# Will this change to a Trainium2 kernel pass its check?

The kernel runs 4 model parts in a row (moonenc, mixerb, ret350, qwenmoe) on the 8 cores of one Trainium2 chip. It is written with Tile and Bass and kept as a source tree under src/, which a build step joins into one file. The check builds it, runs it in the instruction-level simulator with the race detector on, and compares the outputs with a reference. The source before the change passes.

## The change

~~~diff
--- /dev/null
+++ b/src/common/early.py
@@ -0,0 +1,7 @@
+def take(k, reads=(), writes=()):
+    pool = k.nc.gpsimd
+    if reads:
+        pool.keepalive_nop([pool.lower_ap(x) for x in reads])
+    if writes:
+        pool.clobber_nop([pool.lower_ap(x) for x in writes])
+
--- a/src/mixerb/channels.py
+++ b/src/mixerb/channels.py
@@ -89,6 +89,6 @@
     mm.then_inc(s.pe, 1)
     nc.scalar.wait_ge(s.pe, pe + 1)
     nc.scalar.copy(t["y1"], ps).then_inc(s.act, 1)
-    done[s.pe, pe + 1] = [t["y1T"], t["y1U"], k.c["ident"], a.pairs[1][:]]
+    done[s.pe, pe + 1] = [t["y1U"], k.c["ident"], a.pairs[1][:]]
     done[s.act, act + 1] = [t["y1"], a.pairs[1][:]]
 
--- a/src/mixerb/run.py
+++ b/src/mixerb/run.py
@@ -1,4 +1,4 @@
-from src.common import exchange
+from src.common import early, exchange
 from src.mixerb import channels, load, tokens
 def prepare(k, t):
     load.owner_order(k, t)
@@ -9,6 +9,7 @@
     exchange.scatter(k, "chans", t["z_all"], t["z"], "R p (S c) -> S p R c")
 def up(k, t, done):
     channels.normed(k, k.ticks[2], t, done)
+    early.take(k, [t[n] for n in ("w_c0up", "w_c0down", "b_c0up", "b_c0down")], [t[n] for n in ("x2a", "x2b", "mhid", "y1T")])
     channels.up(k, k.ticks[0], k.ticks[2], t, done)
 def down(k, t, done):
     channels.down(k, k.ticks[1], k.ticks[0], t, done)
--- a/src/ret350/head.py
+++ b/src/ret350/head.py
@@ -17,19 +17,18 @@
         for b in range(NB):
             mm = nc.tensor.matmul(qps[:, j, 0:Q], parity(t["rw_q"], j)[:, b], t["hq"][:, b, :], start=b == 0, stop=b == NB - 1)
     mm.then_inc(s.pe, 1)
-    norms(k, s, t, vps[3])
     for c, ps in enumerate(vps):
-        if c == 3:
-            nc.tensor.wait_ge(s.dve, 12)
         for b in range(NB):
             lhs = t["hk"][:, b, c * 128 : c * 128 + 128]
             mm = nc.tensor.matmul(ps, lhs, t["rw_v"][:, b, :], start=b == 0, stop=b == NB - 1)
         mm.then_inc(s.pe, 1)
-        nc.scalar.wait_ge(s.pe, 4 + c)
+        nc.scalar.wait_ge(s.pe, 3 + c)
         nc.scalar.copy(t["vv"][:, c, :], ps).then_inc(s.act, 1)
-    turn(nc, s, t, kps, t["k2"], "k", TOKENS, 1, 12)
-    turn(nc, s, t, qps, t["q2"], "q", Q, 2, 18)
-    nc.tensor.wait_ge(s.dve, 24)
+    turn(nc, s, t, kps, t["k2"], "k", TOKENS, 1, 10)
+    turn(nc, s, t, qps, t["q2"], "q", Q, 2, 16)
+    nc.tensor.wait_ge(s.act, 3)
+    norms(k, s, t, vps[2])
+    nc.tensor.wait_ge(s.dve, 22)
     for c in range(4):
         ps = kps[:, c // 2, (c % 2) * Q : (c % 2) * Q + Q]
         for j in range(2):
@@ -42,6 +41,7 @@
             lhs = t["hq"][:, b, u * 128 : u * 128 + 128]
             mm = nc.tensor.matmul(qps[:, u, :], lhs, t["rw_g"][:, b, :], start=b == 0, stop=b == NB - 1)
         mm.then_inc(s.pe, 1)
+    nc.vector.wait_ge(s.dve, 23)
     for c in range(4):
         nc.vector.wait_ge(s.pe, 8 + c // 2)
         ps = kps[:, c // 2, (c % 2) * Q : (c % 2) * Q + Q]
@@ -57,11 +57,10 @@
     done[s.act, 4] = [t["vv"], a.pairs[0][:]]
     done[s.act, 6] = [t["th"], t["qrs"], a.pairs[2][:]]
     done[s.pool, 1] = [t["qms"], t["qrs"], k.c["minus_half"]]
-    done[s.pe, 3] = [t["ms_all"], t["msq"], k.c["ones32"]]
-    done[s.pe, 7] = [t["rw_v"], a.pairs[3][:], a.pairs[0][:]]
+    done[s.pe, 7] = [t["ms_all"], t["msq"], k.c["ones32"], t["rw_v"], a.pairs[3][:], a.pairs[0][:]]
     done[s.pe, 9] = [t["k2"], t["q2"], a.pairs[1][:]]
     done[s.pe, 11] = [*(t[n] for n in ("rw_k", "rw_q", "rw_g", "hk", "hq")), a.pairs[2][:]]
-    done[s.dve, 12] = [*(t[n] for n in ("hr_all", "ms_all", "msq", "qms")), k.c["cols"], a.pairs[0][:]]
+    done[s.dve, 24] = [*(t[n] for n in ("hr_all", "ms_all", "msq", "qms")), k.c["cols"], a.pairs[0][:]]
     tables = ("cos_k", "sin_k", "cos_q", "sin_q", "fade")
     done[s.dve, 28] = [*(t[n] for n in ("hk", "hq", "k2", "q2", "ta", "tb", "rp", "inv_k", *tables)), a.pairs[1][:]]
     done[s.dve, 30] = [t["sg"], t["th"], a.pairs[2][:]]
@@ -94,10 +93,10 @@
         lhs = t["msq"][:, u * 128 : u * 128 + 128]
         mm = nc.tensor.matmul(ps[:, 4 + u : 5 + u], lhs, one, start=False, stop=True, skip_group_check=True)
     mm.then_inc(s.pe, 1)
-    nc.vector.wait_ge(s.pe, 3)
+    nc.vector.wait_ge(s.pe, 7)
     nc.vector.reciprocal(t["inv_k"], ps[:, 0:4]).then_inc(s.dve, 1)
     nc.vector.tensor_scalar(t["qms"], ps[:, 4:6], 4.0, None, op0=ALU.mult).then_inc(s.dve, 1)
-    nc.gpsimd.wait_ge(s.dve, 12)
+    nc.gpsimd.wait_ge(s.dve, 24)
     norm.power(k, s, t["qrs"], t["qms"])
 def parity(w, j):
     return w.rearrange("p b (n two) -> p b two n", two=2)[:, :, j, :]
--- a/src/ret350/rows.py
+++ b/src/ret350/rows.py
@@ -13,5 +13,5 @@
     nc.vector.wait_ge(s.pe, pe + 1)
     nc.vector.tensor_scalar(t["ms"], ps, 1 / WIDTH, EPS_RMS, op0=ALU.mult, op1=ALU.add).then_inc(s.dve, 1)
     done[s.pe, pe + 1] = [t["sq"], k.c["ones"], a.pairs[0][:]]
-    done[s.dve, dve + 2] = [y1T, t["sq"], t["ms"], a.pairs[0][:]]
+    done[s.dve, dve + 2] = [t["sq"], t["ms"], a.pairs[0][:]]
 
~~~

## Review

The first question is how src/ret350/head.py orders the matmuls, the vector work and the done table before the change, as most edits fall there.

~~~text
$ cat -n src/ret350/head.py | sed -n '1,80p'
1	from concourse import bass
2	from src.common import columns, norm
3	from src.common.types import ACT, ALU
4	from src.ret350.config import NB, OWN, Q, TOKENS
5	def emit(k, s, t, done):
6	    nc, a = k.nc, k.arena
7	    kps, qps = a.bank(1), a.bank(2)
8	    vps = [a.bank(3, 0), a.bank(3, 1), a.bank(0, 0), a.bank(0, 1)]
9	    spread(k, s, t)
10	    for b in range(NB):
11	        nc.tensor.wait_ge(s.dve, b + 1)
12	        for j in range(2):
13	            mm = nc.tensor.matmul(kps[:, j, :], parity(t["rw_k"], j)[:, b], t["hk"][:, b, :], start=b == 0, stop=b == NB - 1)
14	    mm.then_inc(s.pe, 1)
15	    nc.tensor.wait_ge(s.dve, 8)
16	    for j in range(2):
17	        for b in range(NB):
18	            mm = nc.tensor.matmul(qps[:, j, 0:Q], parity(t["rw_q"], j)[:, b], t["hq"][:, b, :], start=b == 0, stop=b == NB - 1)
19	    mm.then_inc(s.pe, 1)
20	    norms(k, s, t, vps[3])
21	    for c, ps in enumerate(vps):
22	        if c == 3:
23	            nc.tensor.wait_ge(s.dve, 12)
24	        for b in range(NB):
25	            lhs = t["hk"][:, b, c * 128 : c * 128 + 128]
26	            mm = nc.tensor.matmul(ps, lhs, t["rw_v"][:, b, :], start=b == 0, stop=b == NB - 1)
27	        mm.then_inc(s.pe, 1)
28	        nc.scalar.wait_ge(s.pe, 4 + c)
29	        nc.scalar.copy(t["vv"][:, c, :], ps).then_inc(s.act, 1)
30	    turn(nc, s, t, kps, t["k2"], "k", TOKENS, 1, 12)
31	    turn(nc, s, t, qps, t["q2"], "q", Q, 2, 18)
32	    nc.tensor.wait_ge(s.dve, 24)
33	    for c in range(4):
34	        ps = kps[:, c // 2, (c % 2) * Q : (c % 2) * Q + Q]
35	        for j in range(2):
36	            lhs = t["k2"][:, j, c * 128 : c * 128 + 128]
37	            mm = nc.tensor.matmul(ps, lhs, t["q2"][:, j, :], start=c % 2 == 0 and j == 0, stop=j == 1, skip_group_check=True)
38	        if c % 2 == 1:
39	            mm.then_inc(s.pe, 1)
40	    for u in range(2):
41	        for b in range(NB):
42	            lhs = t["hq"][:, b, u * 128 : u * 128 + 128]
43	            mm = nc.tensor.matmul(qps[:, u, :], lhs, t["rw_g"][:, b, :], start=b == 0, stop=b == NB - 1)
44	        mm.then_inc(s.pe, 1)
45	    for c in range(4):
46	        nc.vector.wait_ge(s.pe, 8 + c // 2)
47	        ps = kps[:, c // 2, (c % 2) * Q : (c % 2) * Q + Q]
48	        out, inv = t["rp"][:, c, :], t["inv_k"][:, c : c + 1]
49	        nc.vector.scalar_tensor_tensor(out, ps, inv, t["fade"][:, c, :], op0=ALU.mult, op1=ALU.mult).then_inc(s.dve, 1)
50	    for u in range(2):
51	        nc.scalar.wait_ge(s.pe, 10 + u)
52	        nc.scalar.wait_ge(s.pool, 1)
53	        nc.scalar.activation(t["th"][:, u, :], qps[:, u, :], ACT.Tanh, scale=t["qrs"][:, u : u + 1]).then_inc(s.act, 1)
54	        nc.vector.wait_ge(s.act, 5 + u)
55	        nc.vector.scalar_tensor_tensor(t["sg"][:, u, :], t["th"][:, u, :], 1.0, qps[:, u, :], op0=ALU.add, op1=ALU.mult).then_inc(s.dve, 1)
56	    done[s.act, 2] = [a.pairs[3][:]]
57	    done[s.act, 4] = [t["vv"], a.pairs[0][:]]
58	    done[s.act, 6] = [t["th"], t["qrs"], a.pairs[2][:]]
59	    done[s.pool, 1] = [t["qms"], t["qrs"], k.c["minus_half"]]
60	    done[s.pe, 3] = [t["ms_all"], t["msq"], k.c["ones32"]]
61	    done[s.pe, 7] = [t["rw_v"], a.pairs[3][:], a.pairs[0][:]]
62	    done[s.pe, 9] = [t["k2"], t["q2"], a.pairs[1][:]]
63	    done[s.pe, 11] = [*(t[n] for n in ("rw_k", "rw_q", "rw_g", "hk", "hq")), a.pairs[2][:]]
64	    done[s.dve, 12] = [*(t[n] for n in ("hr_all", "ms_all", "msq", "qms")), k.c["cols"], a.pairs[0][:]]
65	    tables = ("cos_k", "sin_k", "cos_q", "sin_q", "fade")
66	    done[s.dve, 28] = [*(t[n] for n in ("hk", "hq", "k2", "q2", "ta", "tb", "rp", "inv_k", *tables)), a.pairs[1][:]]
67	    done[s.dve, 30] = [t["sg"], t["th"], a.pairs[2][:]]
68	def spread(k, s, t):
69	    nc, gain = k.nc, columns.of(k, "r_a")
70	    src = t["hr_all"].rearrange("p r (b g) -> p b r g", b=NB)
71	    for b in range(NB):
72	        dst = t["hk"][:, b].rearrange("p (r g) -> p r g", g=OWN)
73	        if b < 2:
74	            nc.vector.tensor_copy(dst, src[:, b]).then_inc(s.dve, 1)
75	        else:
76	            nc.vector.tensor_scalar(dst, src[:, b], gain[:, b : b + 1], None, op0=ALU.mult).then_inc(s.dve, 1)
77	    by_core = t["hk"].rearrange("p b (r g) -> p b r g", g=OWN)
78	    dst = t["hq"].rearrange("p b (u r i) -> p u b r i", u=2, i=16)
79	    nc.vector.wait_ge(s.dve, NB)
80	    for u in range(2):
~~~

This asks what the remainder of src/ret350/head.py holds: the body of norms, turn and parity, with the semaphores each increments.

~~~text
$ cat -n src/ret350/head.py | sed -n '66,140p'
66	    done[s.dve, 28] = [*(t[n] for n in ("hk", "hq", "k2", "q2", "ta", "tb", "rp", "inv_k", *tables)), a.pairs[1][:]]
67	    done[s.dve, 30] = [t["sg"], t["th"], a.pairs[2][:]]
68	def spread(k, s, t):
69	    nc, gain = k.nc, columns.of(k, "r_a")
70	    src = t["hr_all"].rearrange("p r (b g) -> p b r g", b=NB)
71	    for b in range(NB):
72	        dst = t["hk"][:, b].rearrange("p (r g) -> p r g", g=OWN)
73	        if b < 2:
74	            nc.vector.tensor_copy(dst, src[:, b]).then_inc(s.dve, 1)
75	        else:
76	            nc.vector.tensor_scalar(dst, src[:, b], gain[:, b : b + 1], None, op0=ALU.mult).then_inc(s.dve, 1)
77	    by_core = t["hk"].rearrange("p b (r g) -> p b r g", g=OWN)
78	    dst = t["hq"].rearrange("p b (u r i) -> p u b r i", u=2, i=16)
79	    nc.vector.wait_ge(s.dve, NB)
80	    for u in range(2):
81	        at = bass.ds(k.half * 32 + 16 * u, 16)
82	        nc.vector.tensor_copy(dst[:, u], by_core[:, :, :, at]).then_inc(s.dve, 1)
83	    dst = t["msq"].rearrange("p (u r i) -> p u r i", u=2, i=16)
84	    for u in range(2):
85	        at = bass.ds(k.half * 32 + 16 * u, 16)
86	        nc.vector.tensor_copy(dst[:, u], t["ms_all"][:, :, at]).then_inc(s.dve, 1)
87	def norms(k, s, t, bank):
88	    nc, one = k.nc, k.c["ones32"][0:1, 0:1]
89	    keys, ps = t["ms_all"].rearrange("p r g -> p (r g)"), bank[:, 0:6]
90	    nc.tensor.wait_ge(s.dve, 10)
91	    for c in range(4):
92	        nc.tensor.matmul(ps[:, c : c + 1], keys[:, c * 128 : c * 128 + 128], one, start=c == 0, stop=True, skip_group_check=True)
93	    for u in range(2):
94	        lhs = t["msq"][:, u * 128 : u * 128 + 128]
95	        mm = nc.tensor.matmul(ps[:, 4 + u : 5 + u], lhs, one, start=False, stop=True, skip_group_check=True)
96	    mm.then_inc(s.pe, 1)
97	    nc.vector.wait_ge(s.pe, 3)
98	    nc.vector.reciprocal(t["inv_k"], ps[:, 0:4]).then_inc(s.dve, 1)
99	    nc.vector.tensor_scalar(t["qms"], ps[:, 4:6], 4.0, None, op0=ALU.mult).then_inc(s.dve, 1)
100	    nc.gpsimd.wait_ge(s.dve, 12)
101	    norm.power(k, s, t["qrs"], t["qms"])
102	def parity(w, j):
103	    return w.rearrange("p b (n two) -> p b two n", two=2)[:, :, j, :]
104	def turn(nc, s, t, ps, out, which, n, pe, dve):
105	    c, sn = t["cos_" + which], t["sin_" + which]
106	    ta, tb = t["ta"][:, 0:n], t["tb"][:, 0:n]
107	    nc.vector.wait_ge(s.pe, pe)
108	    for j, last in ((0, ALU.subtract), (1, ALU.add)):
109	        nc.vector.wait_ge(s.dve, dve + 3 * j)
110	        nc.vector.tensor_tensor(ta, ps[:, j, 0:n], c, op=ALU.mult).then_inc(s.dve, 1)
111	        nc.vector.tensor_tensor(tb, ps[:, 1 - j, 0:n], sn, op=ALU.mult).then_inc(s.dve, 1)
112	        nc.vector.wait_ge(s.dve, dve + 3 * j + 2)
113	        nc.vector.tensor_tensor(out[:, j, :], ta, tb, op=last).then_inc(s.dve, 1)
~~~

The head lines show NB + 2 + 2 vector increments from spread, then norms at 11 and 12. Possible hazards: new counts in head, bank(0, 0) shared by norms and the third value product, y1T losing done entries, and a gpsimd nop blocking its queue. What do the channel steps do?

~~~text
$ cat -n src/mixerb/channels.py | sed -n '1,80p'
1	from src.common import columns, norm, transposes, warm
2	from src.common.consts import pick
3	from src.common.types import ACT, ALU
4	from src.mixerb.config import EPS, FB, GROUPS, MAIN, NB, OWN
5	def normed(k, s, t, done):
6	    nc, a = k.nc, k.arena
7	    x2, gains, biases, bias = t["x2"], columns.of(k, "m_c"), columns.of(k, "mb_c"), columns.of(k, "own")[0:OWN]
8	    flips = [a.bank16(0, j)[:, 0 : 3 * OWN].rearrange("p (b t) -> p b t", t=OWN) for j in range(2)]
9	    z = t["z_all"].rearrange("p r c -> p (r c)")
10	    nc.vector.scalar_tensor_tensor(x2, z, bias, t["xm"], op0=ALU.add, op1=ALU.add).then_inc(s.dve, 1)
11	    nc.vector.wait_ge(s.dve, 1)
12	    norm.moments(k, s, [x2[:, 0:384], x2[:, 384:768]], EPS, 1)
13	    norm.apply(k, s, x2, t["hm2"], 1)
14	    warm.fill(k, 10, 2)
15	    nc.tensor.wait_ge(s.dve, 6)
16	    for j in range(2):
17	        transposes.blocks(nc, flips[j], t["hm2"][:, 384 * j : 384 * j + 384], k.c["ident"], 128).then_inc(s.pe, 1)
18	    for b in range(NB):
19	        g, c = gains[:, b : b + 1], biases[:, b : b + 1]
20	        if b < 3:
21	            nc.vector.wait_ge(s.pe, 1)
22	            nc.vector.tensor_scalar(t["hmT"][:, b, :], flips[0][:, b, :], g, c, op0=ALU.mult, op1=ALU.add).then_inc(s.dve, 1)
23	        else:
24	            nc.scalar.wait_ge(s.pe, 2)
25	            nc.scalar.activation(t["hmT"][:, b, :], flips[1][:, b - 3, :], ACT.Identity, bias=c, scale=g).then_inc(s.act, 1)
26	    done[s.dve, 9] = [t["z_all"], t["xm"], x2, k.c["stats"], k.c["mv"], k.c["cols"], t["hm2"], t["hmT"], a.pairs[0][:]]
27	    done[s.act, 3] = [t["hmT"], k.c["cols"], a.pairs[0][:]]
28	    done[s.pool, 1] = [k.c["mv"], k.c["minus_half"]]
29	    done[s.pe, 2] = [t["hm2"], k.c["ident"], k.c["zeros"], a.pairs[0][:], a.pairs[2][:]]
30	def up(k, s, n, t, done):
31	    nc, a = k.nc, k.arena
32	    banks = [a.bank(1, 0), a.bank(1, 1), a.bank(2, 0), a.bank(2, 1)]
33	    warm.fill(k, 3, 2)
34	    nc.vector.tensor_copy(t["x2a"], t["x2"]).then_inc(s.dve, 1)
35	    nc.vector.wait_ge(s.dve, 1)
36	    nc.vector.tensor_tensor(t["x2b"], t["x2"], t["x2a"], op=ALU.subtract).then_inc(s.dve, 1)
37	    for g, (lo, hi) in enumerate(GROUPS):
38	        ps = banks[g][:, 0 : 6 * OWN]
39	        by_block = ps.rearrange("p (m t) -> p m t", t=OWN)
40	        nc.tensor.matmul(by_block, t["b_c0up"], pick(k.c, FB, lo, hi, OWN), start=True, stop=False, skip_group_check=True)
41	        if g == 0:
42	            nc.tensor.wait_ge(n.dve, 9)
43	            nc.tensor.wait_ge(n.act, 3)
44	        for m in range(lo, hi):
45	            out = ps[:, (m - lo) * OWN : (m - lo) * OWN + OWN]
46	            for b in range(NB):
47	                lhs = t["w_c0up"][:, b, m * 128 : m * 128 + 128]
48	                mm = nc.tensor.matmul(out, lhs, t["hmT"][:, b, :], start=False, stop=b == NB - 1, skip_group_check=True)
49	        mm.then_inc(s.pe, 1)
50	        nc.scalar.wait_ge(s.pe, g + 1)
51	        nc.scalar.activation(t["mhid"][:, g], by_block, ACT.Gelu_apprx_tanh).then_inc(s.act, 1)
52	    done[s.pe, 4] = [t["hmT"], t["w_c0up"], t["b_c0up"], k.c["ident"], k.c["zeros"], a.pairs[1][:], a.pairs[2][:]]
53	    done[s.act, 4] = [t["mhid"], a.pairs[1][:], a.pairs[2][:]]
54	    done[s.dve, 2] = [t["x2"], t["x2a"], t["x2b"]]
55	def halves(a):
56	    return [a.bank(3, j)[:, 0 : 3 * OWN].rearrange("p (b t) -> p b t", t=OWN) for j in range(2)]
57	def down(k, s, u, t, done):
58	    nc, a = k.nc, k.arena
59	    outs = halves(a)
60	    nc.tensor.wait_ge(u.dve, 2)
61	    for b in range(NB):
62	        out, cols = outs[b // 3][:, b % 3], slice(b * 128, b * 128 + 128)
63	        eye, one = k.c["ident"][0:OWN, 0:OWN], k.c["ones"][0:1, 0:OWN]
64	        for i, (lhs, rhs) in enumerate(((t["x2a"], eye), (t["x2b"], eye), (t["b_c0down"], one))):
65	            nc.tensor.matmul(out, lhs[:, cols], rhs, start=b % 3 == 0 and i == 0, stop=False, skip_group_check=True)
66	    for m in range(FB):
67	        if m % 6 == 0:
68	            nc.tensor.wait_ge(u.act, m // 6 + 1)
69	        for b in range(NB):
70	            lhs, rhs = t["w_c0down"][:, m, b * 128 : b * 128 + 128], t["mhid"][:, m // 6, m % 6]
71	            mm = nc.tensor.matmul(outs[b // 3][:, b % 3], lhs, rhs, start=False, stop=m == FB - 1, skip_group_check=True)
72	    mm.then_inc(s.pe, 1)
73	    nc.vector.wait_ge(s.pe, 1)
74	    nc.scalar.wait_ge(s.pe, 1)
75	    for n, at in (("y1T", slice(0, MAIN)), ("y1U", slice(MAIN, OWN))):
76	        nc.vector.tensor_copy(t[n][:, 0:3], outs[0][:, :, at]).then_inc(s.dve, 1)
77	        nc.scalar.copy(t[n][:, 3:6], outs[1][:, :, at]).then_inc(s.act, 1)
78	    done[s.pe, 1] = [*(t[n] for n in ("mhid", "w_c0down", "x2a", "x2b", "b_c0down")), k.c["ident"], k.c["ones"], a.pairs[3][:]]
79	    done[s.dve, 1] = done[s.act, 1] = [t["y1T"]]
80	    done[s.dve, 2] = done[s.act, 2] = [t["y1U"], a.pairs[3][:]]
~~~

The head lines did not show who reads y1T. This asks which engine reads and writes y1T in src/ret350/rows.py, whose done entry loses it.

~~~text
$ cat -n src/ret350/rows.py | sed -n '1,20p'
1	from src.common.types import ALU
2	from src.ret350.config import EPS_RMS, OWN, RB, WIDTH
3	def emit(k, s, y, t, y1T, done, first):
4	    nc, a, (pe, dve) = k.nc, k.arena, first
5	    sq, ps = t["sq"][:, 0 : y1T.shape[1]], a.bank(0, 0)[0:1, 0:OWN]
6	    nc.vector.wait_ge(y.dve, 1)
7	    nc.vector.wait_ge(y.act, 1)
8	    nc.vector.tensor_tensor(sq, y1T, y1T, op=ALU.mult).then_inc(s.dve, 1)
9	    nc.tensor.wait_ge(s.dve, dve + 1)
10	    for b in range(RB):
11	        mm = nc.tensor.matmul(ps, k.c["ones"][:, 0:1], sq[:, b % y1T.shape[1], :], start=b == 0, stop=b == RB - 1)
12	    mm.then_inc(s.pe, 1)
13	    nc.vector.wait_ge(s.pe, pe + 1)
14	    nc.vector.tensor_scalar(t["ms"], ps, 1 / WIDTH, EPS_RMS, op0=ALU.mult, op1=ALU.add).then_inc(s.dve, 1)
15	    done[s.pe, pe + 1] = [t["sq"], k.c["ones"], a.pairs[0][:]]
16	    done[s.dve, dve + 2] = [y1T, t["sq"], t["ms"], a.pairs[0][:]]
~~~

The question is where y1T, x2a, x2b and mhid are named over the whole of src/.

~~~text
$ grep -rnE 'y1T|"x2a"|"x2b"|mhid|y1U' src
src/mixerb/plan.py:23:    ("x2a", [OWN, WIDTH], BF16),
src/mixerb/plan.py:24:    ("x2b", [OWN, WIDTH], BF16),
src/mixerb/plan.py:26:    ("mhid", [128, 4, FB // 4, OWN], BF16),
src/mixerb/plan.py:34:    t |= a.pack(arena.HAND, arena.HAND + 1664, [("y1T", [128, NB, MAIN], BF16), ("y1U", [128, NB, OWN - MAIN], BF16)])
src/mixerb/channels.py:34:    nc.vector.tensor_copy(t["x2a"], t["x2"]).then_inc(s.dve, 1)
src/mixerb/channels.py:36:    nc.vector.tensor_tensor(t["x2b"], t["x2"], t["x2a"], op=ALU.subtract).then_inc(s.dve, 1)
src/mixerb/channels.py:51:        nc.scalar.activation(t["mhid"][:, g], by_block, ACT.Gelu_apprx_tanh).then_inc(s.act, 1)
src/mixerb/channels.py:53:    done[s.act, 4] = [t["mhid"], a.pairs[1][:], a.pairs[2][:]]
src/mixerb/channels.py:54:    done[s.dve, 2] = [t["x2"], t["x2a"], t["x2b"]]
src/mixerb/channels.py:64:        for i, (lhs, rhs) in enumerate(((t["x2a"], eye), (t["x2b"], eye), (t["b_c0down"], one))):
src/mixerb/channels.py:70:            lhs, rhs = t["w_c0down"][:, m, b * 128 : b * 128 + 128], t["mhid"][:, m // 6, m % 6]
src/mixerb/channels.py:75:    for n, at in (("y1T", slice(0, MAIN)), ("y1U", slice(MAIN, OWN))):
src/mixerb/channels.py:78:    done[s.pe, 1] = [*(t[n] for n in ("mhid", "w_c0down", "x2a", "x2b", "b_c0down")), k.c["ident"], k.c["ones"], a.pairs[3][:]]
src/mixerb/channels.py:79:    done[s.dve, 1] = done[s.act, 1] = [t["y1T"]]
src/mixerb/channels.py:80:    done[s.dve, 2] = done[s.act, 2] = [t["y1U"], a.pairs[3][:]]
src/mixerb/channels.py:86:    for n, at in (("y1T", slice(0, MAIN)), ("y1U", slice(MAIN, OWN))):
src/mixerb/channels.py:92:    done[s.pe, pe + 1] = [t["y1T"], t["y1U"], k.c["ident"], a.pairs[1][:]]
src/schedule.py:97:            ret350.rows_out(k, rt, mx["y1T"], done)
src/schedule.py:99:        ret350.send_rows(k, rt, mx["y1T"])
src/schedule.py:109:        ret350.up(k, rt, mx["y1T"])
src/ret350/rows.py:3:def emit(k, s, y, t, y1T, done, first):
src/ret350/rows.py:5:    sq, ps = t["sq"][:, 0 : y1T.shape[1]], a.bank(0, 0)[0:1, 0:OWN]
src/ret350/rows.py:8:    nc.vector.tensor_tensor(sq, y1T, y1T, op=ALU.mult).then_inc(s.dve, 1)
src/ret350/rows.py:11:        mm = nc.tensor.matmul(ps, k.c["ones"][:, 0:1], sq[:, b % y1T.shape[1], :], start=b == 0, stop=b == RB - 1)
src/ret350/rows.py:16:    done[s.dve, dve + 2] = [y1T, t["sq"], t["ms"], a.pairs[0][:]]
src/ret350/run.py:3:def rows_out(k, t, y1T, done):
src/ret350/run.py:4:    rows.emit(k, k.ticks[2], k.ticks[1], t, y1T, done, first=(2, 9))
src/ret350/run.py:5:def send_rows(k, t, y1T):
src/ret350/run.py:6:    exchange.gather(k, "hr", t["hr_all"], y1T.rearrange("p b t -> p (b t)"), "R p f -> S p R f")
src/ret350/run.py:17:def up(k, t, y1T):
src/ret350/run.py:18:    ffn.up(k, k.ticks[1], t, y1T)
src/ret350/ffn.py:6:def up(k, s, t, y1T):
src/ret350/ffn.py:14:            nc.tensor.matmul(out, k.c["ident"], y1T[:, at, 0:OWN], start=first, stop=False, skip_group_check=True)
src/ret350/ffn.py:54:        done[s.pe, 5] = [y1T, *(t[n] for n in ("sel", "po0_all", "po1_all", "sq", "col", "hrT", "rw_up")), *(k.c[n] for n in ("ident", "ones", "zeros", "ones32")), *(a.pairs[i][:] for i in (1, 2, 3))]
~~~

The first read of src/mixerb/channels.py ended at line 80. This asks what rows in lines 81 to 95 reads, since its pe entry loses y1T.

~~~text
$ cat -n src/mixerb/channels.py | sed -n '81,100p'
81	def rows(k, s, y, t, done, first):
82	    nc, a, (pe, act) = k.nc, k.arena, first
83	    ps = a.bank16(1, 0)[0:OWN, 0 : NB * 128]
84	    nc.tensor.wait_ge(y.dve, 2)
85	    nc.tensor.wait_ge(y.act, 2)
86	    for n, at in (("y1T", slice(0, MAIN)), ("y1U", slice(MAIN, OWN))):
87	        for b in range(NB):
88	            mm = nc.tensor.transpose(ps[at, b * 128 : b * 128 + 128], t[n][:, b, :], k.c["ident"])
89	    mm.then_inc(s.pe, 1)
90	    nc.scalar.wait_ge(s.pe, pe + 1)
91	    nc.scalar.copy(t["y1"], ps).then_inc(s.act, 1)
92	    done[s.pe, pe + 1] = [t["y1T"], t["y1U"], k.c["ident"], a.pairs[1][:]]
93	    done[s.act, act + 1] = [t["y1"], a.pairs[1][:]]
~~~

The y1T grep did not show src/ret350/run.py as a whole. The question is which ticks retain passes to head and to the later mix, and in how many sections.

~~~text
$ cat -n src/ret350/run.py | sed -n '1,30p'
1	from src.common import exchange, ticks
2	from src.ret350 import ffn, head, load, mix, rows
3	def rows_out(k, t, y1T, done):
4	    rows.emit(k, k.ticks[2], k.ticks[1], t, y1T, done, first=(2, 9))
5	def send_rows(k, t, y1T):
6	    exchange.gather(k, "hr", t["hr_all"], y1T.rearrange("p b t -> p (b t)"), "R p f -> S p R f")
7	    exchange.gather(k, "ms", t["ms_all"], t["ms"], "R p f -> S p R f")
8	def fold_late(k, t):
9	    with ticks.section(k, "ret_fold") as done:
10	        load.fold_rows(k, k.ticks[3], t, ("w_v", "w_g"), done)
11	def retain(k, t):
12	    with ticks.section(k, "ret_head") as done:
13	        head.emit(k, k.ticks[2], t, done)
14	        mix.emit(k, k.ticks[0], k.ticks[2], t, done)
15	    for u in range(2):
16	        exchange.scatter(k, f"po{u}", t[f"po{u}_all"], t[f"po{u}"], "R (S i) f -> S (R i) f", sizes={"i": 16})
17	def up(k, t, y1T):
18	    ffn.up(k, k.ticks[1], t, y1T)
19	def down(k, t, done):
20	    ffn.down(k, k.ticks[2], t, done)
21	def flip(k, t, done):
22	    ffn.rows(k, k.ticks[0], t, done)
~~~

The head and channels lines call norm.power and norm.moments from src/common/norm.py. The question is where gpsimd works in these, ahead of or behind the new nops.

~~~text
$ cat -n src/common/norm.py | sed -n '1,40p'
1	from src.common import warm
2	from src.common.types import ALU
3	def moments(k, s, parts, eps, dve):
4	    nc, n, rows = k.nc, len(parts), rows_of(parts[0])
5	    stats, mv = k.c["stats"][rows], k.c["mv"][rows]
6	    for i, part in enumerate(parts):
7	        nc.vector.bn_stats(stats[:, 6 * i : 6 * i + 6], part).then_inc(s.dve, 1)
8	    nc.vector.wait_ge(s.dve, dve + n)
9	    nc.vector.bn_aggr(mv[:, 0:2], stats[:, 0 : 6 * n]).then_inc(s.dve, 1)
10	    nc.vector.wait_ge(s.dve, dve + n + 1)
11	    nc.vector.tensor_scalar(mv[:, 2:3], mv[:, 1:2], eps, None, op0=ALU.add).then_inc(s.dve, 1)
12	    nc.gpsimd.wait_ge(s.dve, dve + n + 2)
13	    power(k, s, mv[:, 3:4], mv[:, 2:3])
14	def apply(k, s, x, h, pool):
15	    mv = k.c["mv"][rows_of(x)]
16	    k.nc.vector.wait_ge(s.pool, pool)
17	    k.nc.vector.tensor_scalar(h, x, mv[:, 0:1], mv[:, 3:4], op0=ALU.subtract, op1=ALU.mult).then_inc(s.dve, 1)
18	def power(k, s, out, x):
19	    half = k.c["minus_half"][rows_of(x), 0 : x.shape[1]]
20	    k.nc.gpsimd.tensor_tensor(out, x, half, op=ALU.pow).then_inc(s.pool, 1)
21	def rows_of(x):
22	    return slice(x.start_partition(), x.start_partition() + x.shape[0])
23	def columns(k, s, ps, squares, col, scale, eps, pe, dve, pool, spare):
24	    nc, n = k.nc, squares[0].shape[1]
25	    total, diag = ps[0:n, n : n + 1], col[0:n, 2 : 2 + n]
26	    for i, sq in enumerate(squares):
27	        mm = nc.tensor.matmul(total, sq, k.c["ones"][:, 0:1], start=i == 0, stop=i == len(squares) - 1)
28	    mm.then_inc(s.pe, 1)
29	    nc.vector.wait_ge(s.pe, pe + 1)
30	    nc.vector.tensor_scalar(col[0:n, 0:1], total, scale, eps, op0=ALU.mult, op1=ALU.add).then_inc(s.dve, 1)
31	    nc.gpsimd.wait_ge(s.dve, dve + 1)
32	    power(k, s, col[0:n, 1:2], col[0:n, 0:1])
33	    nc.vector.wait_ge(s.pool, pool + 1)
34	    nc.vector.tensor_scalar(diag, k.c["ident32"][0:n, 0:n], col[0:n, 1:2], None, op0=ALU.mult).then_inc(s.dve, 1)
35	    warm.fill(k, 4, spare)
36	    nc.tensor.wait_ge(s.dve, dve + 2)
37	    nc.tensor.matmul(ps[:, 0:n], k.c["ones32"][0:n, :], diag, start=True, stop=True).then_inc(s.pe, 1)
~~~

The question here is whether src/ret350/mix.py writes bank 0 or depends on counts that norms moved.

~~~text
$ cat -n src/ret350/mix.py | sed -n '1,62p'
1	from src.common import norm, transposes, warm
2	from src.common.types import ACT, ALU
3	from src.ret350.config import EPS_LN
4	def emit(k, s, h, t, done):
5	    nc, a = k.nc, k.arena
6	    mix = a.bank(3)
7	    outs = [a.bank(1), a.bank(2)]
8	    mv = k.c["mv"]
9	    nc.tensor.wait_ge(h.dve, 28)
10	    nc.tensor.wait_ge(h.act, 4)
11	    for u in range(2):
12	        for c in range(4):
13	            mm = nc.tensor.matmul(mix[:, u, :], t["rp"][:, c, u * 128 : u * 128 + 128], t["vv"][:, c, :], start=c == 0, stop=c == 3)
14	        mm.then_inc(s.pe, 1)
15	    for u in range(2):
16	        nc.vector.wait_ge(s.pe, 1 + u)
17	        nc.vector.bn_stats(k.c["stats"][:, 6 * u : 6 * u + 6], mix[:, u, :]).then_inc(s.dve, 1)
18	        nc.vector.wait_ge(s.dve, 3 * u + 1)
19	        nc.vector.bn_aggr(mv[:, 4 * u : 4 * u + 2], k.c["stats"][:, 6 * u : 6 * u + 6]).then_inc(s.dve, 1)
20	        nc.vector.wait_ge(s.dve, 3 * u + 2)
21	        nc.vector.wait_ge(h.dve, 29 + u)
22	        mean = mv[:, 4 * u : 4 * u + 1]
23	        nc.vector.scalar_tensor_tensor(t["m"][:, u, :], mix[:, u, :], mean, t["sg"][:, u, :], op0=ALU.subtract, op1=ALU.mult).then_inc(s.dve, 1)
24	    by_u = mv.rearrange("p (u f) -> p f u", f=4)
25	    nc.vector.scalar_tensor_tensor(by_u[:, 2, :], t["qms"], EPS_LN / 4, by_u[:, 1, :], op0=ALU.mult, op1=ALU.add).then_inc(s.dve, 1)
26	    nc.gpsimd.wait_ge(s.dve, 7)
27	    norm.power(k, s, by_u[:, 3, :], by_u[:, 2, :])
28	    nc.gpsimd.wait_ge(s.pool, 1)
29	    nc.gpsimd.tensor_tensor(by_u[:, 3, :], by_u[:, 3, :], t["qrs"], op=ALU.mult).then_inc(s.pool, 1)
30	    for u in range(2):
31	        ps = a.bank16(0, u)[:, 0:512].rearrange("p (j q) -> p j q", q=128)
32	        warm.fill(k, 5 - 4 * u, 1)
33	        nc.tensor.wait_ge(s.dve, 3 * u + 3)
34	        transposes.blocks(nc, ps, t["m"][:, u, :], k.c["ident"], 128).then_inc(s.pe, 1)
35	        nc.vector.wait_ge(s.pe, 3 + u)
36	        nc.vector.tensor_copy(t["mT"][:, :, u * 128 : u * 128 + 128], ps).then_inc(s.dve, 1)
37	    for u in range(2):
38	        nc.tensor.wait_ge(s.dve, 8 + u)
39	        for half in range(2):
40	            for j in range(4):
41	                lhs, rhs = t["mT"][:, j, u * 128 : u * 128 + 128], t["rw_o"][:, j, half * 512 : half * 512 + 512]
42	                mm = nc.tensor.matmul(outs[u][:, half, :], lhs, rhs, start=j == 0, stop=j == 3)
43	        mm.then_inc(s.pe, 1)
44	    for u in range(2):
45	        po = t[f"po{u}"].rearrange("p (h n) -> p h n", h=2)
46	        scale = mv[:, 4 * u + 3 : 4 * u + 4]
47	        nc.scalar.wait_ge(s.pe, 5 + u)
48	        nc.scalar.wait_ge(s.pool, 2)
49	        nc.scalar.activation(po[:, 0], outs[u][:, 0, :], ACT.Copy, scale=scale).then_inc(s.act, 1)
50	        nc.vector.wait_ge(s.pe, 5 + u)
51	        nc.vector.wait_ge(s.pool, 2)
52	        nc.vector.tensor_scalar(po[:, 1], outs[u][:, 1, :], scale, None, op0=ALU.mult).then_inc(s.dve, 1)
53	    done[s.pool, 2] = [mv, t["qrs"], k.c["minus_half"]]
54	    done[s.act, 1] = [t["po0"]]
55	    done[s.act, 2] = [t["po1"], mv, a.pairs[1][:], a.pairs[2][:]]
56	    done[s.dve, 10] = [t["po0"]]
57	    done[s.pe, 6] = [t["rp"], t["vv"], t["m"], t["mT"], t["rw_o"], k.c["ident"], k.c["zeros"], *(p[:] for p in a.pairs)]
58	    done[s.dve, 11] = [k.c["stats"], mv, t["m"], t["sg"], t["mT"], t["po1"], t["qms"], *(p[:] for p in a.pairs)]
~~~

run.py showed ffn.up after the exchanges. The question is how src/ret350/ffn.py reads y1T and what it writes near HAND.

~~~text
$ cat -n src/ret350/ffn.py | sed -n '1,75p'
1	from src.common import columns, norm, warm
2	from src.common.types import ACT, ALU
3	from src.ret350.config import EPS_RMS, FB, OWN, RB, WIDTH
4	def banks(a):
5	    return [a.bank(3, j)[:, 0 : 4 * OWN].rearrange("p (b t) -> p b t", t=OWN) for j in range(2)]
6	def up(k, s, t, y1T):
7	    nc, a = k.nc, k.arena
8	    x2, ps = banks(a), a.bank(2, 0)
9	    gain = columns.of(k, "r_m")
10	    done = {}
11	    with k.tc.tile_critical(name="ret_up", done=done):
12	        for j, out, at in ((0, x2[0], slice(0, 4)), (1, x2[1][:, 0:2], slice(4, 6)), (1, x2[1][:, 2:4], slice(0, 2))):
13	            first = at.start != 0 or j == 0
14	            nc.tensor.matmul(out, k.c["ident"], y1T[:, at, 0:OWN], start=first, stop=False, skip_group_check=True)
15	        for u in range(2):
16	            for b in range(RB):
17	                part = t[f"po{u}_all"][:, b * 128 : b * 128 + 128]
18	                mm = nc.tensor.matmul(x2[b // 4][:, b % 4], part, t["sel"][:, u, :], start=False, stop=False, skip_group_check=True)
19	        mm.then_inc(s.pe, 1)
20	        nc.scalar.wait_ge(s.pe, 1)
21	        nc.vector.wait_ge(s.pe, 1)
22	        for i in range(2):
23	            if i == 1:
24	                nc.scalar.wait_ge(s.dve, 1)
25	                nc.vector.wait_ge(s.act, 1)
26	            at = slice(4 * i, 4 * i + 4)
27	            nc.scalar.activation(t["sq"][:, at], x2[i], ACT.Square).then_inc(s.act, 1)
28	            at = slice(4 - 4 * i, 8 - 4 * i)
29	            nc.vector.tensor_tensor(t["xg"][:, at], x2[1 - i], gain[:, at].unsqueeze(2).to_broadcast([128, 4, OWN]), op=ALU.mult).then_inc(s.dve, 1)
30	        warm.fill(k, 5, 1)
31	        nc.tensor.wait_ge(s.act, 2)
32	        norm.columns(k, s, ps, [t["sq"][:, b, :] for b in range(RB)], t["col"], 1 / WIDTH, EPS_RMS, 1, 2, 0, 1)
33	        nc.vector.wait_ge(s.pe, 3)
34	        for j in range(2):
35	            at = slice(4 * j, 4 * j + 4)
36	            each = ps[:, 0:OWN].unsqueeze(1).to_broadcast([128, 4, OWN])
37	            nc.vector.tensor_tensor(t["hrT"][:, at], t["xg"][:, at], each, op=ALU.mult).then_inc(s.dve, 1)
38	        warm.fill(k, 3, 1)
39	        nc.tensor.wait_ge(s.dve, 6)
40	        for g in range(2):
41	            ps = a.bank(1, g)
42	            for m in range(8 * g, 8 * g + 8):
43	                out = ps[:, (m % 8) * OWN : (m % 8) * OWN + OWN]
44	                for b in range(RB):
45	                    lhs = t["rw_up"][:, b, m * 128 : m * 128 + 128]
46	                    mm = nc.tensor.matmul(out, lhs, t["hrT"][:, b, :], start=m % 8 == 0 and b == 0, stop=b == RB - 1, skip_group_check=True)
47	            mm.then_inc(s.pe, 1)
48	            nc.scalar.wait_ge(s.pe, 4 + g)
49	            ps = ps.rearrange("p (m t) -> p m t", t=OWN)
50	            nc.scalar.activation(t["rhid"][:, 8 * g : 8 * g + 8, :], ps, ACT.Gelu_apprx_tanh).then_inc(s.act, 1)
51	        done[s.pool, 1] = [t["col"], k.c["minus_half"]]
52	        done[s.act, 2] = [t["sq"], a.pairs[3][:]]
53	        done[s.act, 4] = [t["rhid"], a.pairs[1][:]]
54	        done[s.pe, 5] = [y1T, *(t[n] for n in ("sel", "po0_all", "po1_all", "sq", "col", "hrT", "rw_up")), *(k.c[n] for n in ("ident", "ones", "zeros", "ones32")), *(a.pairs[i][:] for i in (1, 2, 3))]
55	        done[s.dve, 6] = [k.c["ident32"], *(t[n] for n in ("xg", "col", "hrT")), k.c["cols"], a.pairs[2][:], a.pairs[3][:]]
56	def down(k, s, t, done):
57	    nc, x2 = k.nc, banks(k.arena)
58	    for m in range(FB):
59	        for b in range(RB):
60	            lhs = t["rw_down"][:, m, b * 128 : b * 128 + 128]
61	            mm = nc.tensor.matmul(x2[b // 4][:, b % 4], lhs, t["rhid"][:, m, :], start=False, stop=m == FB - 1, skip_group_check=True)
62	    mm.then_inc(s.pe, 1)
63	    nc.vector.wait_ge(s.pe, 1)
64	    for j in range(2):
65	        nc.vector.tensor_copy(t["y2T"][:, 4 * j : 4 * j + 4], x2[j]).then_inc(s.dve, 1)
66	    done[s.pe, 1] = [t["rhid"], t["rw_down"], k.arena.pairs[3][:]]
67	    done[s.dve, 2] = [t["y2T"], k.arena.pairs[3][:]]
68	def rows(k, s, t, done):
69	    nc, a = k.nc, k.arena
70	    ps = a.bank16(1, 0)[0:OWN, :]
71	    for b in range(RB):
72	        mm = nc.tensor.transpose(ps[:, b * 128 : b * 128 + 128], t["y2T"][:, b, :], k.c["ident"])
73	    mm.then_inc(s.pe, 1)
74	    nc.vector.wait_ge(s.pe, 1)
75	    nc.vector.tensor_copy(t["y2"], ps).then_inc(s.dve, 1)
~~~

The y1T grep showed src/mixerb/plan.py packing y1T at arena.HAND. This asks which tiles of other parts are packed at HAND, WORK and SLOT bases.

~~~text
$ grep -rnE 'a\.pack\(|a\.put\(|arena\.[A-Z]' src
src/qwenmoe/plan.py:44:    t = a.pack(arena.SMALL_QWENMOE, arena.HAND, SMALL)
src/qwenmoe/plan.py:45:    tail = arena.SLOT_C + 32768
src/qwenmoe/plan.py:46:    t |= a.pack(tail, arena.SLAB, [("raw", [128, *RAW], BF16), ("wf_k", [128, NB, COLS], BF16)])
src/qwenmoe/plan.py:47:    t |= a.pack(arena.WORK + 10240, arena.WORK + 12288, [("ftmp", [128, 2, COLS], F32)])
src/qwenmoe/plan.py:48:    t |= a.pack(arena.SLOT_A + 32768, arena.SLOT_B, [("wf_q", [128, NB, COLS], BF16)])
src/qwenmoe/plan.py:50:    t |= a.pack(arena.SLOT_B, arena.SLOT_B + 24576, on)
src/qwenmoe/plan.py:51:    t |= a.pack(arena.LAND - 5120, arena.LAND, [("vtmp", [128, 2, 2, COLS], F32)])
src/qwenmoe/plan.py:52:    t |= a.pack(arena.WORK, arena.LAND - 5120, WORK)
src/qwenmoe/plan.py:53:    t |= a.pack(arena.LAND, arena.TABLES_RET350, LAND)
src/mixerb/plan.py:33:    t = a.pack(arena.SMALL_MIXERB, arena.SMALL_RET350, SMALL)
src/mixerb/plan.py:34:    t |= a.pack(arena.HAND, arena.HAND + 1664, [("y1T", [128, NB, MAIN], BF16), ("y1U", [128, NB, OWN - MAIN], BF16)])
src/mixerb/plan.py:35:    t |= a.pack(arena.HAND + 1664, arena.WORK, [("xm", [OWN, WIDTH], BF16), ("y1", [OWN, WIDTH], BF16)])
src/mixerb/plan.py:36:    t |= a.pack(arena.SLOT_C, arena.SLAB, WEIGHTS)
src/mixerb/plan.py:37:    t |= a.pack(arena.SPARE + 5632, arena.LAND, [("td_raw", [128, TB, 8 * OWN], BF16)])
src/mixerb/plan.py:38:    t |= a.pack(arena.SLOT_A, arena.SLOT_B, [("w_c0down", [128, FB, WIDTH], BF16)])
src/mixerb/plan.py:39:    t |= a.pack(arena.WORK, arena.LAND, WORK)
src/mixerb/plan.py:40:    t |= a.pack(arena.LAND_MIXERB, arena.TABLES_RET350, LAND)
src/schedule.py:21:        self.arena = arena.Arena(self.nc)
src/schedule.py:22:        self.c = self.arena.pack(arena.CONST, arena.CONST_TAIL, consts.plan())
src/schedule.py:26:        self.rows_of_columns = self.arena.pack(arena.LAND - 512, arena.LAND, columns.plan_rows())["col_rows"]
src/ret350/plan.py:71:    t = a.pack(arena.SMALL_RET350, arena.SMALL_QWENMOE, SMALL)
src/ret350/plan.py:72:    t |= a.pack(arena.CONST_TAIL, arena.SMALL_MOONENC, [("ms", [1, OWN], F32), ("msq", [1, Q], F32)])
src/ret350/plan.py:73:    t |= a.pack(arena.HAND + 5248, arena.WORK, [("y2", [OWN, WIDTH], BF16)])
src/ret350/plan.py:74:    t |= a.pack(arena.SPARE, arena.SPARE + 5632, SCRATCH)
src/ret350/plan.py:75:    t["gap3"] = a.put("gap3", [128, Q], F32, arena.SPARE)
src/ret350/plan.py:76:    t |= a.pack(arena.TABLES_RET350, arena.SLOT_A, TABLES)
src/ret350/plan.py:77:    t |= a.pack(arena.SLOT_B, arena.SLOT_C, WEIGHTS)
src/ret350/plan.py:78:    t |= a.pack(arena.SLOT_C, arena.SLAB, [("rw_up", [128, RB, FF], BF16)])
src/ret350/plan.py:79:    t |= a.pack(arena.SLOT_A, arena.SLOT_B, [("rw_down", [128, FB, WIDTH], BF16)])
src/ret350/plan.py:80:    t |= a.pack(arena.WORK, arena.WORK + 12288, ROWS)
src/ret350/plan.py:81:    t |= a.pack(arena.WORK, arena.WORK + 12288, LATE)
src/ret350/plan.py:82:    t |= a.pack(arena.WORK, arena.WORK + 4608, [("rtmp", [128, 2, V], F32)])
src/ret350/plan.py:83:    turns = arena.LAND - 4096
src/ret350/plan.py:84:    t |= a.pack(arena.WORK + 12288, turns, WORK) | a.pack(turns, arena.LAND, TURN)
src/ret350/plan.py:85:    t |= a.pack(turns, arena.LAND, NORM)
src/ret350/plan.py:86:    t |= a.pack(arena.HAND, arena.HAND + 1664, [("y2T", [128, RB, OWN], BF16)])
src/ret350/plan.py:87:    t |= a.pack(arena.LAND, arena.LAND_MIXERB, LAND)
src/moonenc/plan.py:46:    t = a.pack(arena.SMALL_MOONENC, arena.SMALL_MIXERB, SMALL)
src/moonenc/plan.py:47:    t |= a.pack(arena.HAND, arena.WORK, HAND)
src/moonenc/plan.py:48:    t |= a.pack(arena.WORK, arena.SPARE, WORK)
(44 lines in all)
~~~

The mix lines close bank 0: PE waits for h.dve 28, above the moved reads at 23 and 24, and ffn.up reads y1T on PE. The question is whether ms_all, msq, qms or inv_k share bytes with TURN, NORM or WORK tiles.

~~~text
$ cat -n src/ret350/plan.py | sed -n '5,84p'
5	    ("inv_k", [128, 4], F32),
6	    ("qms", [128, 2], F32),
7	    ("qrs", [128, 2], F32),
8	    ("ld16", [1, 1], BF16),
9	    ("ld", [128, 1], F32),
10	    ("off0", [128, 2, 4], I32),
11	    ("off1", [128, 8], F32),
12	    ("off", [128, 4], F32),
13	    ("sel", [128, 2, OWN], BF16),
14	]
15	SCRATCH = [
16	    ("gap0", [128, Q], I32),
17	    ("gap1", [128, Q], F32),
18	    ("gap2", [128, Q], F32),
19	    ("trig", [128, 2, 4, HALF], BF16),
20	]
21	TABLES = [
22	    ("cos_k", [HALF, TOKENS], BF16),
23	    ("sin_k", [HALF, TOKENS], BF16),
24	    ("cos_q", [HALF, Q], BF16),
25	    ("sin_q", [HALF, Q], BF16),
26	    ("fade", [128, 4, Q], F32),
27	]
28	WEIGHTS = [
29	    ("rw_q", [128, RB, QK], BF16),
30	    ("rw_k", [128, RB, QK], BF16),
31	    ("rw_v", [128, RB, V], BF16),
32	    ("rw_g", [128, RB, V], BF16),
33	    ("rw_o", [128, 4, WIDTH], BF16),
34	]
35	ROWS = [
36	    ("hk", [128, NB, TOKENS], BF16),
37	    ("hq", [128, NB, Q], BF16),
38	]
39	WORK = [
40	    ("vv", [128, 4, V], BF16),
41	    ("th", [128, 2, V], F32),
42	    ("sg", [128, 2, V], BF16),
43	    ("rp", [128, 4, Q], BF16),
44	    ("hrT", [128, RB, OWN], BF16),
45	    ("q2", [128, 2, Q], BF16),
46	    ("k2", [128, 2, TOKENS], BF16),
47	]
48	NORM = [
49	    ("sq", [128, RB, OWN], BF16),
50	    ("xg", [128, RB, OWN], F32),
51	    ("col", [OWN, 2 + OWN], F32),
52	]
53	TURN = [
54	    ("ta", [128, TOKENS], F32),
55	    ("tb", [128, TOKENS], F32),
56	]
57	LATE = [
58	    ("m", [128, 2, V], BF16),
59	    ("mT", [128, 4, Q], BF16),
60	    ("po0", [128, WIDTH], BF16),
61	    ("po1", [128, WIDTH], BF16),
62	    ("rhid", [128, FB, OWN], BF16),
63	]
64	LAND = [
65	    ("hr_all", [128, 8, NB * OWN], BF16),
66	    ("po0_all", [128, WIDTH], BF16),
67	    ("po1_all", [128, WIDTH], BF16),
68	    ("ms_all", [1, 8, OWN], F32),
69	]
70	def place(a):
71	    t = a.pack(arena.SMALL_RET350, arena.SMALL_QWENMOE, SMALL)
72	    t |= a.pack(arena.CONST_TAIL, arena.SMALL_MOONENC, [("ms", [1, OWN], F32), ("msq", [1, Q], F32)])
73	    t |= a.pack(arena.HAND + 5248, arena.WORK, [("y2", [OWN, WIDTH], BF16)])
74	    t |= a.pack(arena.SPARE, arena.SPARE + 5632, SCRATCH)
75	    t["gap3"] = a.put("gap3", [128, Q], F32, arena.SPARE)
76	    t |= a.pack(arena.TABLES_RET350, arena.SLOT_A, TABLES)
77	    t |= a.pack(arena.SLOT_B, arena.SLOT_C, WEIGHTS)
78	    t |= a.pack(arena.SLOT_C, arena.SLAB, [("rw_up", [128, RB, FF], BF16)])
79	    t |= a.pack(arena.SLOT_A, arena.SLOT_B, [("rw_down", [128, FB, WIDTH], BF16)])
80	    t |= a.pack(arena.WORK, arena.WORK + 12288, ROWS)
81	    t |= a.pack(arena.WORK, arena.WORK + 12288, LATE)
82	    t |= a.pack(arena.WORK, arena.WORK + 4608, [("rtmp", [128, 2, V], F32)])
83	    turns = arena.LAND - 4096
84	    t |= a.pack(arena.WORK + 12288, turns, WORK) | a.pack(turns, arena.LAND, TURN)
~~~

The plan lines show msq and ms_all apart from ta, tb, k2 and q2, so later norms reads keep their bytes. The w_c0down load order and how the detector treats nop operands stay open; the question is whether the changed kernel passes.

## Verdict

1. The change moves norms behind both turns, renumbers counts, adds gpsimd nops and drops y1T from two reader entries.
2. Counts: spread gives dve 10, the turns 16 and 22, norms 23 and 24, the scores 28. On pe, the values give 3 to 6, norms 7, the scores 8 and 9. head.py waits match these.
3. Bank (0, 0): before, norms used (0, 1), guarded by dve 12. Now PE waits act 3, the copy of vps[2]. mix.py line 9 waits dve 28, above 24, before PE uses pair 0 again.
4. No wait cycle in head: PE needs act 3 and dve 10, both reached without norms; DVE then meets pe 7 and gpsimd dve 24. inv_k is guarded by dve 23.
5. msq, ms_all and the qms group lie apart from ta, tb, q2 and k2 in ret350/plan.py.
6. y1T: the sq product precedes a PE wait (rows.py line 9); the transposes are on PE. y2T at HAND is written after the ret350 down matmuls on PE (ffn.py lines 58 to 65), behind those reads.
7. The nops follow the section's gpsimd power in normed. Open: the w_c0down load order, and how Tile and the detector take clobber operands ahead of real writes. Those writes follow pool 1, pe 1 and z_all, so earlier users are likely ordered. Weighed as the largest risk, likely harmless.

Forecast: passes.

## The check

~~~text
tile_stack_moonenc_mixerb_ret350_qwenmoe.py: 48 modules, 1787 lines
Relative error of output 0 in the simulator: 4.227e-03
Relative error of output 1 in the simulator: 5.051e-03
Relative error of output 2 in the simulator: 7.279e-03
Relative error of output 3 in the simulator: 8.061e-03
1 passed
~~~

## What the pass rests on

The check passed, so the answer passes held; it did not show why. The choice is the PE wait for s.act 3 ahead of norms in src/ret350/head.py, because norms now writes bank (0, 0) that ScalarE reads. The question is whether its removal makes the check fail.

nc.tensor.wait_ge(s.act, 3) in src/ret350/head.py guards bank (0, 0). ScalarE copies the third value product from vps[2] into vv with its third increment of s.act, and norms then writes columns 0 to 5 of the same bank by matmul. The remaining PE wait in norms, s.dve 10, covers spread and not that copy. Without the wait the PE writes are unordered with the ScalarE read, so the race detector should stop the run with a data race on pair 0.

~~~diff
--- a/src/ret350/head.py
+++ b/src/ret350/head.py
@@ -26,7 +26,6 @@
         nc.scalar.copy(t["vv"][:, c, :], ps).then_inc(s.act, 1)
     turn(nc, s, t, kps, t["k2"], "k", TOKENS, 1, 10)
     turn(nc, s, t, qps, t["q2"], "q", Q, 2, 16)
-    nc.tensor.wait_ge(s.act, 3)
     norms(k, s, t, vps[2])
     nc.tensor.wait_ge(s.dve, 22)
     for c in range(4):
~~~

The build should succeed and the run should fail with RaceCondition on pair0, between the norms matmul on PE and the ScalarE copy of vps[2] into vv.

~~~text
tile_stack_moonenc_mixerb_ret350_qwenmoe.py: 48 modules, 1786 lines
E   concourse.bass_interp.WorkerRaceCondition: Worker process crashed during simulation: 1 (exit code 1), 2 (exit code 1), 3 (exit code 1), 4 (exit code 1), 5 (exit code 1), 6 (exit code 1), 7 (exit code 1), 8 (exit code 1)
E   Worker 1 raised bass_rust.PsumBankConflict: PSUM bank conflict (core 0): PE WRITE(pair0) and the earlier Activation READ(pair0) both use PSUM bank 0, partitions 0-31, and nothing orders them: the earlier instruction is Activation instruction #73 and engine PE is only synchronized with Activation instructions through #70. Two engines may not access one 2048-byte PSUM bank within the same 32-partition quadrant at the same time, reads included and whether or not their bytes overlap (here partitions 0-127 on Activation and 0-127 on PE): the bank is one single-ported RAM per partition and the hardware does not arbitrate. On trn2 the NEFF runs to completion and NRT reports TRAINIUM_NC_ERROR_TYPE_PSUM_COLLISION (NRT_EXEC_COMPLETED_WITH_ERR, code 1004), a colliding read can return corrupted data and a colliding Activation or DVE write is mostly dropped; measured for every pairing of a PE write, an Activation read or write and a DVE read or write in one block, clean across quadrants and across banks. Order the two with a semaphore wait, or put them on different banks. (neuron-cc's schedul
E   Prior Instruction I-1982 : ACT TensorCopy wait:S[dve2]>=27 out=[dt.bfloat16@timed_kernel/vv_208_set+1024:[[2048, 128], [1, 512]]] in=[dt.float32@pair0_set:[[1024, 128], [1, 512]]]  update:S[act2]++1 layer=timed_kernel
E   Current Instruction I-2014 :  PE Matmult wait:S[DMAHOSTGEN0_88]>=48 out=[dt.float32@pair0_set:[[1024, 128], [1, 1]]] in=[dt.float32@timed_kernel/ones32_98_set:[[128, 1], [1, 1]], dt.float32@timed_kernel/ms_all_224_set:[[512, 1], [1, 128]]] start_tensor_calc=True stop_tensor_calc=True tile_size=(32, 128) tile_position=(0, 0)  layer=timed_kernel
E   Prior READ AP: PhysicalAccessPattern(ap=[[1024, 128], [1, 512]], offset=0, dtype=dt.float32, dynamic_ap_info=None, memref='pair0', memsetref='pair0_set', shape_register=None, bass_ap=None)
E   Current WRITE AP: PhysicalAccessPattern(ap=[[1024, 128], [1, 1]], offset=0, dtype=dt.float32, dynamic_ap_info=None, memref='pair0', memsetref='pair0_set', shape_register=None, bass_ap=None)
E   Prior Instruction Traceback:
E     File "test_sim_stack_moonenc_mixerb_ret350_qwenmoe.py", line 1161, in test_tile_stack_moonenc_mixerb_ret350_qwenmoe
E       _rtest()
E     File "test_sim_stack_moonenc_mixerb_ret350_qwenmoe.py", line 867, in test_tile_stack_moonenc_mixerb_ret350_qwenmoe
E       _ret = tile_stack_moonenc_mixerb_ret350_qwenmoe_kernel(tc, ins, outs)
E     File "src/main.py:8, in tile_stack_moonenc_mixerb_ret350_qwenmoe_kernel
E       schedule__run(tc, ins, outs)
E     File "src/schedule.py:104, in schedule__run
E       ret350_run__retain(k, rt)
E     File "src/ret350/run.py:13, in ret350_run__retain
E       ret350_head__emit(k, k.ticks[2], t, done)
E     File "src/ret350/head.py:26, in ret350_head__emit
E       nc.scalar.copy(t["vv"][:, c, :], ps).then_inc(s.act, 1)
E   Current Instruction Traceback:
E     File "test_sim_stack_moonenc_mixerb_ret350_qwenmoe.py", line 1161, in test_tile_stack_moonenc_mixerb_ret350_qwenmoe
E       _rtest()
E     File "test_sim_stack_moonenc_mixerb_ret350_qwenmoe.py", line 867, in test_tile_stack_moonenc_mixerb_ret350_qwenmoe
E       _ret = tile_stack_moonenc_mixerb_ret350_qwenmoe_kernel(tc, ins, outs)
E     File "src/main.py:8, in tile_stack_moonenc_mixerb_ret350_qwenmoe_kernel
E       schedule__run(tc, ins, outs)
E     File "src/schedule.py:104, in schedule__run
E       ret350_run__retain(k, rt)
E     File "src/ret350/run.py:13, in ret350_run__retain
E       ret350_head__emit(k, k.ticks[2], t, done)
E     File "src/ret350/head.py:29, in ret350_head__emit
E       ret350_head__norms(k, s, t, vps[2])
E     File "src/ret350/head.py:90, in ret350_head__norms
E       nc.tensor.matmul(ps[:, c : c + 1], keys[:, c * 128 : c * 128 + 128], one, start=c == 0, stop=True, skip_group_check=True)
E   (The other workers' errors are in this exception's `raised`, and on stderr.)
1 failed
~~~

## Why

In the changed src/ret350/head.py norms writes vps[2], half 0 of pair0, from which ScalarE has copied the third value product into vv. The PE wait for s.act 3 puts that copy ahead of the norms matmuls. The changed kernel passed; with this wait alone removed, the run failed with PsumBankConflict, naming the PE write at line 90 and the earlier Activation read at line 26 as unordered. The runs do not isolate the gpsimd nops, the y1T entries or the new dve counts.

In both passing versions, where norms and a value product shared a bank, a PE wait stood between the other engine's read of the first result and the PE write of the second, s.dve 12 before the change and s.act 3 after it; without the latter the run failed.

Read before the verdict: src/ret350/head.py:1-80, src/ret350/head.py:66-140, src/mixerb/channels.py:1-80, src/ret350/rows.py:1-20, src/mixerb/channels.py:81-100, src/ret350/run.py:1-30, src/common/norm.py:1-40, src/ret350/mix.py:1-62, src/ret350/ffn.py:1-75, src/ret350/plan.py:5-84.
